# Will this change to a Trainium2 kernel pass its check?

The kernel runs 3 model parts in a row (tinyllama, hgrn, minicpm2) on the 8 cores of one Trainium2 chip. It is written with Tile and Bass and kept as a source tree under src/, which a build step joins into one file. The check builds it, runs it in the instruction-level simulator with the race detector on, and compares the outputs with a reference. The source before the change passes.

## The change

~~~diff
--- a/src/common/rows.py
+++ b/src/common/rows.py
@@ -10,6 +10,13 @@
     for h in range(2):
         out.append((lambda t, h=h: t[64 * h : 64 * h + 64, 8 * whole : 8 * whole + 4, at : at + width], rest[:, h]))
     return out
+def cut(pieces, step):
+    out = []
+    for part, src in pieces:
+        for lo in range(0, src.shape[1], step):
+            mid = slice(lo, min(lo + step, src.shape[1]))
+            out.append((lambda t, part=part, mid=mid: part(t)[:, mid], src[:, mid]))
+    return out
 def join_halves(cx, every, col, n, *after):
     v = every.rearrange("p (c h) f -> p c h f", h=2)
     cx.hold(cx.nc.scalar, *after)
--- a/src/common/stream.py
+++ b/src/common/stream.py
@@ -1,7 +1,7 @@
 from src.common.order import Mark
 class Load:
-    def __init__(self, name, shape, pieces):
-        self.name, self.shape, self.pieces = name, shape, pieces
+    def __init__(self, name, shape, pieces, calm=False):
+        self.name, self.shape, self.pieces, self.calm = name, shape, pieces, calm
         self.after, self.freed, self.mark, self.tile = [], None, None, None
     def bytes(self):
         n = 2
@@ -20,7 +20,7 @@
         self.cx, self.queue = cx, [x for x in loads if not isinstance(x, Pad)]
         self.loads = {x.name: x for x in loads if isinstance(x, Load)}
         self.sems = [cx.tc.alloc_semaphore(f"stream{k}") for k in range(self.SEMS)]
-        self.counts, self.sent = [0] * self.SEMS, 0
+        self.counts, self.sent, self.flying = [0] * self.SEMS, 0, []
         size = cx.arena.end["ring"] - cx.arena.start["ring"]
         head, live = 0, []
         for x in loads:
@@ -56,9 +56,12 @@
             for y in x.after:
                 cx.hold(nc.sync, *y.freed)
             for part, source in x.pieces:
+                if x.calm:
+                    cx.hold(nc.sync, *self.flying[:1])
                 source = source(nc.sync) if callable(source) else source
                 nc.sync.dma_start(out=part(x.tile), in_=source).then_inc(self.sems[k], 16)
                 self.counts[k] += 16
+                self.flying = [*self.flying[-1:], Mark(self.sems[k], self.counts[k])]
             x.mark = Mark(self.sems[k], self.counts[k])
     def _may_go(self, x):
         return x.mark() is not None if isinstance(x, Gate) else callable(x) or all(y.freed is not None for y in x.after)
--- a/src/hgrn/ffn_out.py
+++ b/src/hgrn/ffn_out.py
@@ -12,9 +12,6 @@
     cx.hold(nc.vector, m, s.x1[i])
     s.y1[i] = cx.dve.tick(nc.vector.tensor_tensor(p.y1[i][:], bank.f[:, 0:OWN], p.x1[:, i, :], ALU.add))
     cx.arena.wide.give(bank, s.y1[i])
-def send_rows(cx, s, *after):
-    p, tiles = s.p, []
-    for every, own in zip([*p.y0all, *p.y1all], [*p.y0, *p.y1]):
-        tiles.append((every[:], own[:]))
-    s.rows = cx.exchange.to_first("rows", tiles, *s.y0.values(), *s.y1.values(), *after)
+def send_rows(cx, name, tiles, rows, marks, *after):
+    return cx.exchange.to_first(name, [(every[:], own[:]) for every, own in zip(tiles, rows)], *marks.values(), *after)
 
--- a/src/hgrn/weights.py
+++ b/src/hgrn/weights.py
@@ -1,5 +1,5 @@
 from src.common.order import Mark
-from src.common.rows import paired, plain
+from src.common.rows import cut, paired, plain
 from src.common.stream import Load
 from src.common.types import ALU
 from src.hgrn.config import D, FF, HALF, OWN
@@ -11,7 +11,7 @@
         Load("yu_half", [128, 12, 2 * HALF], []),
         Load("yuf", [128, 12, 3 * OWN], yuf),
         Load("h_wgu", [128, 12, 2 * FF], paired(ins["w_mgate"], 0, FF, OWN) + paired(ins["w_mup"], FF, FF, OWN)),
-        Load("h_wd", [128, 4, D], plain(ins["w_mdown"])),
+        Load("h_wd", [128, 4, D], cut(plain(ins["w_mdown"]), 1), calm=True),
     ]
 def vectors(ins):
     return [("h_" + n, ins[n]) for n in ("g_a", "b_u", "b_f", "g_m")]
--- a/src/minicpm2/weights.py
+++ b/src/minicpm2/weights.py
@@ -1,5 +1,5 @@
 from src.common.order import Mark
-from src.common.rows import paired, plain
+from src.common.rows import cut, paired, plain
 from src.common.stream import Load
 from src.common.types import ALU
 from src.minicpm2.config import BLOCKS, E, FF, FF_BLOCKS, FF_ROWS, GROUPS, N, OWN, QKV
@@ -8,13 +8,15 @@
     qkv = []
     for n, lo, w in (("w_q", 0, OWN), ("w_k", OWN, E), ("w_v", OWN + E, E)):
         qkv += paired(ins[n], lo, w, OWN)
+    calm = lambda name, shape, pieces, step: Load(name, shape, cut(pieces, step), calm=True)
+    down = [(lambda t: t[:].rearrange("p (c j) n -> p c (j n)", j=FF_BLOCKS), ins["w_down"].rearrange("(c p j) n -> p c (j n)", p=FF_ROWS, j=FF_BLOCKS))]
     return [
-        Load("k3", [128, N, BLOCKS * E], cache("k_past")),
-        Load("wqkv3", [128, 12, QKV], qkv),
-        Load("v3", [128, N, BLOCKS * E], cache("v_past")),
-        Load("wo3", [64, 8 * GROUPS, OWN], plain(ins["w_o"], p=64)),
-        Load("wgu3", [128, 12, 2 * FF], paired(ins["w_gate"], 0, FF, OWN) + paired(ins["w_up"], FF, FF, OWN)),
-        Load("wd3", [FF_ROWS, 32, OWN], [(lambda t: t[:].rearrange("p (c j) n -> p c (j n)", j=FF_BLOCKS), ins["w_down"].rearrange("(c p j) n -> p c (j n)", p=FF_ROWS, j=FF_BLOCKS))]),
+        calm("k3", [128, N, BLOCKS * E], cache("k_past"), 3),
+        calm("wqkv3", [128, 12, QKV], qkv, 8),
+        calm("v3", [128, N, BLOCKS * E], cache("v_past"), 3),
+        calm("wo3", [64, 8 * GROUPS, OWN], plain(ins["w_o"], p=64), 12),
+        calm("wgu3", [128, 12, 2 * FF], paired(ins["w_gate"], 0, FF, OWN) + paired(ins["w_up"], FF, FF, OWN), 2),
+        calm("wd3", [FF_ROWS, 32, OWN], down, 2),
     ]
 def vectors(ins):
     return [("m_" + n, ins[n]) for n in ("g_a", "g_m")]
--- a/src/schedule.py
+++ b/src/schedule.py
@@ -21,10 +21,16 @@
             recurrence_feed_forward(cx, h)
         with cx.critical("decode_attention"):
             decode_attention(cx, h, m)
-        store_prompt(cx, h)
+        store_y0(cx, h)
         tc.no_sync_barrier()
-        with cx.critical("decode_feed_forward"):
-            decode_feed_forward(cx, m)
+        with cx.critical("decode_hidden"):
+            decode_hidden(cx, h, m)
+        store_y1(cx, h)
+        tc.no_sync_barrier()
+        with cx.critical("decode_last"):
+            m_ffn.ffn_out(cx, m)
+            cx.exchange.finish()
+            arrived(cx, [m.p.y2all], [m.y2all])
         cx.nc.sync.dma_start(out=outs[2][:, :], in_=m.p.y2all[:].rearrange("p c n -> p (c n)"))
 def states(cx):
     t, h, m = SimpleNamespace(), SimpleNamespace(), SimpleNamespace()
@@ -126,6 +132,7 @@
     m_entry.entry(cx, m)
     m.seen["x"] = m.xall
     m_project.clear_queries(cx, m)
+    y0_here = h_out.send_rows(cx, "y0r", h.p.y0all, h.p.y0, h.y0)
     run(keys)
     m_warm.warm_up(cx, m, 6)
     m_project.project(cx, m)
@@ -134,25 +141,25 @@
     m_warm.warm_up(cx, m, 10)
     m_values.values(cx, m)
     m_warm.warm_up(cx, m, 16)
-    h_out.send_rows(cx, h, m.mixall)
+    arrived(cx, h.p.y0all, [y0_here, m.mixall])
+def decode_hidden(cx, h, m):
     m_output.output(cx, m)
+    y1_here = h_out.send_rows(cx, "y1r", h.p.y1all, h.p.y1, h.y1, m.mixall)
     m_warm.warm_up(cx, m, 14)
-    arrived(cx, [*h.p.y0all, *h.p.y1all], [h.rows, m.x1all])
-def decode_feed_forward(cx, m):
     m_ffn.ffn_in(cx, m)
     m_warm.warm_up(cx, m, 12)
-    m_ffn.ffn_out(cx, m)
-    cx.exchange.finish()
-    arrived(cx, [m.p.y2all], [m.y2all])
+    arrived(cx, h.p.y1all, [y1_here, m.hall])
 def arrived(cx, tiles, marks):
     sp = cx.nc.sync
     cx.hold(sp, *marks)
     sp.clobber_nop([sp.lower_ap(t[:]) for t in tiles])
-def store_prompt(cx, h):
-    sp, (y0, y1, _) = cx.nc.sync, cx.outs
+def store_y0(cx, h):
+    sp, out = cx.nc.sync, cx.outs[0]
     for i in range(3):
-        rows = slice(128 * i, 128 * i + 128)
-        sp.dma_start(out=y0[rows, 0:NEXT_D].rearrange("t (c n) -> t c n", c=8), in_=h.p.y0all[i][:, :, 0:NEXT])
-        sp.dma_start(out=y0[rows, NEXT_D:].rearrange("t (c n) -> t c n", c=8), in_=h.p.y0all[i][:, :, NEXT:])
-        sp.dma_start(out=y1[rows, :], in_=h.p.y1all[i][:].rearrange("p c n -> p (c n)"))
+        rows = out[128 * i : 128 * i + 128, :]
+        sp.dma_start(out=rows[:, 0:NEXT_D].rearrange("t (c n) -> t c n", c=8), in_=h.p.y0all[i][:, :, 0:NEXT])
+        sp.dma_start(out=rows[:, NEXT_D:].rearrange("t (c n) -> t c n", c=8), in_=h.p.y0all[i][:, :, NEXT:])
+def store_y1(cx, h):
+    for i in range(3):
+        cx.nc.sync.dma_start(out=cx.outs[1][128 * i : 128 * i + 128, :], in_=h.p.y1all[i][:].rearrange("p c n -> p (c n)"))
 
~~~

## Review

Into what order of phases, critical sections and barriers in src/schedule.py does the split of decode_feed_forward fall, and what runs before and after each store?

~~~text
$ cat -n src/schedule.py | sed -n '1,80p'
1	from types import SimpleNamespace
2	from src.common.consts import Consts
3	from src.common.context import Context
4	from src.common.order import pause, run, step, weave
5	from src.common.pipes import warm
6	from src.common.stream import Gate, Stream
7	from src.common.vectors import Vectors, own_rows
8	from src.hgrn import ffn_in as h_in, ffn_out as h_out, gates as h_gates, output as h_output, plan as h_plan, weights as h_weights
9	from src.minicpm2 import cache as m_cache, entry as m_entry, ffn as m_ffn, output as m_output, plan as m_plan, project as m_project, scores as m_scores, values as m_values, warm as m_warm, weights as m_weights
10	from src.tinyllama.config import NEXT, NEXT_D
11	from src.tinyllama import attend as t_attend, entry as t_entry, ffn_in as t_in, ffn_out as t_out, output as t_output, plan as t_plan, project as t_project, weights as t_weights
12	def build(tc, ins, outs):
13	    cx = Context(tc, ins, outs)
14	    with cx.stack:
15	        t, h, m = states(cx)
16	        with cx.critical("prompt"):
17	            prompt(cx, t, h, m)
18	        with cx.critical("recurrence"):
19	            recurrence(cx, t, h)
20	        with cx.critical("recurrence_feed_forward"):
21	            recurrence_feed_forward(cx, h)
22	        with cx.critical("decode_attention"):
23	            decode_attention(cx, h, m)
24	        store_prompt(cx, h)
25	        tc.no_sync_barrier()
26	        with cx.critical("decode_feed_forward"):
27	            decode_feed_forward(cx, m)
28	        cx.nc.sync.dma_start(out=outs[2][:, :], in_=m.p.y2all[:].rearrange("p c n -> p (c n)"))
29	def states(cx):
30	    t, h, m = SimpleNamespace(), SimpleNamespace(), SimpleNamespace()
31	    ti, hi, mi = cx.inputs("tinyllama"), cx.inputs("hgrn"), cx.inputs("minicpm2")
32	    cx.consts = Consts(cx)
33	    names, pieces = own_rows(h_weights.vectors(hi) + m_weights.vectors(mi))
34	    t.vectors = h.vectors = m.vectors = Vectors(cx, "late", names, pieces, cx.nc.gpsimd)
35	    t.own = Vectors(cx, "own_g", ["g", "g+"], t_weights.own_pieces(cx, ti), cx.nc.gpsimd)
36	    t.gains = Vectors(cx, "gains", range(16), t_weights.gain_pieces(ti), cx.nc.scalar, step=4)
37	    gate = lambda d, i: Gate(lambda: d.get(i))
38	    tl, hl, ml = t_weights.loads(cx, ti), h_weights.loads(hi), m_weights.loads(mi)
39	    t.x1all, t.y0T, h.mixed, h.x1all, h.parts, m.seen = {}, {}, {}, {}, {}, {}
40	    rotary = lambda: t_weights.rotary(cx, t.p)
41	    t.mixed = {}
42	    order = [*tl[:6], rotary, *tl[6:-3], gate(t.x1all, 1), *tl[-3:], *hl[:-1], gate(h.x1all, 0), hl[-1], *ml[:4], gate(m.seen, "x"), *ml[4:]]
43	    cx.stream = Stream(cx, order)
44	    t.p = t_plan.plan(cx)
45	    h.p = h_plan.plan(cx, t.p)
46	    m.p = m_plan.plan(cx, h.p)
47	    for s, names in ((t, "r hT projected turned v qkT p_read pT_read attended mixT x1 x1_turned hid parts down y0"), (h, "prepared s x1 x1_turned hid y1")):
48	        for n in names.split():
49	            setattr(s, n, {})
50	    t.glu_done, t.next = None, h.p
51	    h.y0T, h.y0, h.trailed, h.done, h.gate_free = t.y0T, t.y0, [None, None], [None, None], [None, None]
52	    m.keys = {}
53	    return t, h, m
54	def prompt(cx, t, h, m):
55	    three = range(3)
56	    t.vectors.clear()
57	    cx.stream.advance()
58	    cx.consts.identity(t.gains.load)
59	    cx.consts.masks()
60	    cx.exchange.open()
61	    t.gains.turn()
62	    for i in three:
63	        t_entry.entry(cx, t, i)
64	    t_weights.shape_rotary(cx, t.p)
65	    t.own.load()
66	    t_weights.own_columns(cx, t.p)
67	    t.vectors.load(t.vectors.cleared)
68	    h_weights.bias(cx, h.p)
69	    m_weights.rotary(cx, m.p)
70	    projects, attends, outputs, x1s, ins, outs, t.ends = ([f(cx, t, i) for i in three] for f in (t_project.project, t_attend.attend, t_output.output, t_output.finish, t_in.ffn_in, t_out.ffn_out, t_out.finish))
71	    warm(cx, 8, t.p.hT[0][:, 0:4, :].rearrange("p k t -> p (k t)"), *t.hT[0])
72	    step(*projects[:2])
73	    run(projects[0])
74	    step(projects[2])
75	    run(projects[1])
76	    weave(attends[0], projects[2])
77	    step(attends[1], attends[1])
78	    run(outputs[0], attends[1])
79	    t.vectors.turn()
80	    t.own.turn()
~~~

Lines 22 to 28 of src/schedule.py give the old order: decode_attention, store_prompt, no_sync_barrier, decode_feed_forward, then the y2 store. Line 42 gives the stream order with a gate on h.x1all before h_wd and a gate on m.seen before wgu3 and wd3. The change also throttles stream loads with holds on marks of earlier transfers. How does src/common/stream.py allot ring memory, pick semaphores, hold the queue and let a reader wait on a load?

~~~text
$ cat -n src/common/stream.py | sed -n '1,80p'
1	from src.common.order import Mark
2	class Load:
3	    def __init__(self, name, shape, pieces):
4	        self.name, self.shape, self.pieces = name, shape, pieces
5	        self.after, self.freed, self.mark, self.tile = [], None, None, None
6	    def bytes(self):
7	        n = 2
8	        for x in self.shape[1:]:
9	            n *= x
10	        return -(-n // 32) * 32
11	class Pad:
12	    def __init__(self, size):
13	        self.size = size
14	class Gate:
15	    def __init__(self, mark):
16	        self.mark = mark
17	class Stream:
18	    SEMS = 14
19	    def __init__(self, cx, loads):
20	        self.cx, self.queue = cx, [x for x in loads if not isinstance(x, Pad)]
21	        self.loads = {x.name: x for x in loads if isinstance(x, Load)}
22	        self.sems = [cx.tc.alloc_semaphore(f"stream{k}") for k in range(self.SEMS)]
23	        self.counts, self.sent = [0] * self.SEMS, 0
24	        size = cx.arena.end["ring"] - cx.arena.start["ring"]
25	        head, live = 0, []
26	        for x in loads:
27	            if isinstance(x, Pad):
28	                head += x.size
29	            if not isinstance(x, Load):
30	                continue
31	            if head + x.bytes() > size:
32	                head = 0
33	            lo, hi = head, head + x.bytes()
34	            x.after = [y for a, b, y in live if a < hi and lo < b]
35	            left = [(a, min(b, lo), y) for a, b, y in live if a < lo] + [(max(a, hi), b, y) for a, b, y in live if b > hi]
36	            live = left + [(lo, hi, x)]
37	            x.tile = cx.arena.tile("ring", x.name, x.shape, at=lo)
38	            head = hi
39	    def advance(self):
40	        cx, nc = self.cx, self.cx.nc
41	        while self.queue and self._may_go(self.queue[0]):
42	            x = self.queue.pop(0)
43	            if isinstance(x, Gate):
44	                cx.hold(nc.sync, x.mark())
45	                continue
46	            if callable(x):
47	                x()
48	                continue
49	            if not x.pieces:
50	                x.mark = [m for y in x.after for m in y.freed]
51	                continue
52	            k = self.sent % self.SEMS
53	            self.sent += 1
54	            if self.counts[k]:
55	                cx.hold(nc.sync, Mark(self.sems[k], self.counts[k]))
56	            for y in x.after:
57	                cx.hold(nc.sync, *y.freed)
58	            for part, source in x.pieces:
59	                source = source(nc.sync) if callable(source) else source
60	                nc.sync.dma_start(out=part(x.tile), in_=source).then_inc(self.sems[k], 16)
61	                self.counts[k] += 16
62	            x.mark = Mark(self.sems[k], self.counts[k])
63	    def _may_go(self, x):
64	        return x.mark() is not None if isinstance(x, Gate) else callable(x) or all(y.freed is not None for y in x.after)
65	    def get(self, name):
66	        self.advance()
67	        x = self.loads[name]
68	        assert x.mark is not None, f"{name} has not been sent for"
69	        return x.tile, x.mark
70	    def free(self, name, *marks):
71	        self.loads[name].freed = marks
72	        self.advance()
~~~

Lines 52 to 62 of src/common/stream.py put all pieces of a load on one semaphore. Hazards: H1, calm waits on a count while a later transfer on it flies; H2, stream waits blocking sync; H3, sends and receivers split in two; H4, y0all and y1all memory; H5, the new critical boundaries. What does Mark in src/common/order.py carry?

~~~text
$ cat -n src/common/order.py | sed -n '1,80p'
1	from collections import namedtuple
2	Mark = namedtuple("Mark", "sem value section", defaults=(None,))
3	class Progress:
4	    def __init__(self, cx, name):
5	        self.cx, self.sem, self.count = cx, cx.tc.alloc_semaphore(name), 0
6	    def tick(self, inst):
7	        inst.then_inc(self.sem, 1)
8	        self.count += 1
9	        return self.now()
10	    def now(self):
11	        return Mark(self.sem, self.count, self.cx.section) if self.count else None
12	class Holds:
13	    def __init__(self, cx):
14	        self.cx, self.passed = cx, {}
15	    def __call__(self, engine, *marks):
16	        for m in marks:
17	            if m is None or m.section not in (None, self.cx.section):
18	                continue
19	            key = engine.engine, m.sem.name, m.section
20	            if self.passed.get(key, 0) < m.value:
21	                engine.wait_ge(m.sem, m.value)
22	                self.passed[key] = m.value
23	def run(*stages):
24	    for s in stages:
25	        for _ in s:
26	            pass
27	def step(*stages):
28	    for s in stages:
29	        next(s, None)
30	def pause(gaps):
31	    for _ in range(gaps):
32	        yield
33	def weave(main, *others):
34	    left = list(others)
35	    for _ in main:
36	        while left:
37	            if next(left[0], left) is left:
38	                left.pop(0)
39	                continue
40	            break
41	    run(*left)
~~~

The old single send was named by h.rows, and the arrival waited for it. The change makes two to_first sends. Where do to_first, ends, finish and open of the exchange stand in src/, and who calls them?

~~~text
$ grep -rnE 'to_first|exchange|def (ends|finish|open|hold|critical)' src
src/minicpm2/output.py:18:    s.x1all = cx.exchange.gather("x13", p.xall[1][:], p.xm[1][:], end, stat)
src/minicpm2/values.py:34:    s.mixall = cx.exchange.gather("mix3", p.mixall[:], p.mix[:].rearrange("p g i c -> p (g i c)"), end)
src/minicpm2/ffn.py:28:    s.hall = cx.exchange.gather("hid3", p.hall[:], p.hT[:], end)
src/minicpm2/ffn.py:39:    s.y2all = cx.exchange.gather("y2", p.y2all[:], p.y2[:], end)
src/minicpm2/entry.py:24:    s.xall = cx.exchange.gather("x3", p.xall[0][:], p.xm[0][:], end, stat)
src/schedule.py:60:    cx.exchange.open()
src/schedule.py:101:    part = cx.exchange.ends("part")
src/schedule.py:105:    h.msg_free, h.flow_free = cx.exchange.ends("y0"), [t.y0[2]]
src/schedule.py:110:    out = lambda i, slot, *before: h_out.ffn_out(cx, h, i, slot, *cx.exchange.ends(*before))
src/schedule.py:111:    weave(ins[0], h_output.output(cx, h, 2, 0, *cx.exchange.ends("s0")), pause(4), h.x1s[1])
src/schedule.py:145:    cx.exchange.finish()
src/common/reduce.py:26:    return cx.exchange.scatter(name, every[:], stage[:].rearrange("p c n -> p (c n)"), *ends)
src/common/exchange.py:21:    def to_first(self, name, tiles, *after):
src/common/exchange.py:34:    def open(self):
src/common/exchange.py:38:    def ends(self, *kinds):
src/common/exchange.py:40:    def finish(self):
src/common/context.py:3:from src.common.exchange import Exchange
src/common/context.py:12:        self.exchange = Exchange(self)
src/common/context.py:22:    def critical(self, name):
src/common/context.py:30:    def hold_pool(self, *marks):
src/tinyllama/ffn_out.py:13:    s.parts[i] = yield from send_partial(cx, f"part{i}", p.stage[slot], p.parts[i], groups_of(NEXT, REST), hid, rows, *here, s.hid[i], s.attended[2], *cx.exchange.ends("mix"))
src/tinyllama/ffn_out.py:18:def finish(cx, s, i):
src/tinyllama/ffn_out.py:28:    s.y0T[i] = cx.exchange.gather(f"y0t{i}", s.next.y0T[i][:], p.y0m[i][:], out, stat)
src/tinyllama/output.py:10:    s.mixed[i] = yield from send_partial(cx, f"mix{i}", p.stage[i % 2], p.mixed[i], groups_of(NEXT, REST), lhs, [w[:, k, :] for k in range(2)], here, s.mixT[i], *cx.exchange.ends(f"mix{i - 2}"))
src/tinyllama/output.py:13:def finish(cx, s, i):
src/tinyllama/output.py:25:    s.x1all[i] = cx.exchange.gather(f"x1{i}", p.x1all[i][:], p.x1m[i][:], end, stat)
src/hgrn/ffn_out.py:9:def finish(cx, s, i):
src/hgrn/ffn_out.py:19:    s.rows = cx.exchange.to_first("rows", tiles, *s.y0.values(), *s.y1.values(), *after)
src/hgrn/output.py:13:def finish(cx, s, i):
src/hgrn/output.py:32:    s.x1all[i] = cx.exchange.gather(f"x1_2{i}", p.x1all[i][:], p.x1m[i][:], end, stat, s.x1m_clear)
~~~

Line 17 of src/common/order.py drops a mark that carries the name of another section. The new decode_hidden sends y1 under the marks of h.y1, a further hazard, H6. Which queue, semaphores, target and waits does src/common/exchange.py give to_first, gather and finish?

~~~text
$ cat -n src/common/exchange.py | sed -n '1,80p'
1	from concourse.replica_groups import get_cc_xor_peer_info
2	from src.common.order import Mark
3	from src.common.types import F32, I32
4	NODE = 128
5	class Exchange:
6	    ARRIVALS = 16
7	    def __init__(self, cx):
8	        self.cx, self.sent = cx, []
9	    def gather(self, name, every, mine, *after):
10	        return self._send(name, every, mine, after, repeat="R p f -> S p R f")
11	    def scatter(self, name, every, mine, *after):
12	        return self._send(name, every, mine, after, rearrange="R p (S f) -> S p R f")
13	    def _send(self, name, every, mine, after, **pattern):
14	        cx, pool = self.cx, self.cx.nc.gpsimd
15	        arrived, done = (cx.tc.alloc_semaphore(f"{name}_{end}") for end in ("in", "out"))
16	        cx.hold(pool, *after)
17	        pool.remote_dma_broadcast_einops(every.bitcast(I32), mine.bitcast(I32), remote_sem=arrived, local_sem=done, **pattern)
18	        end = Mark(done, pool.remote_dma_broadcast_local_sem_inc)
19	        self.sent.append((name, end))
20	        return Mark(arrived, self.ARRIVALS)
21	    def to_first(self, name, tiles, *after):
22	        cx, pool = self.cx, self.cx.nc.gpsimd
23	        arrived, done = (cx.tc.alloc_semaphore(f"{name}_{end}") for end in ("in", "out"))
24	        cx.hold(pool, *after)
25	        for arm in pool.switch_core_id(n=NODE):
26	            routes = [get_cc_xor_peer_info(arm.logical - arm.logical % 8 + r, r) for r in range(8)]
27	            total, mine = len(tiles) * sum(x.peer_dma_mask.bit_count() for x in routes), routes[arm.logical % 8]
28	            for every, own in tiles:
29	                pool.remote_dma(every[:, arm.logical % 8, :], own, remote_sem=arrived, local_sem=done, pid=mine.peer_pid, routing_id=mine.peer_routing_id, dma_engine_mask=mine.peer_dma_mask)
30	            pool.wait_ge(done, len(tiles) * mine.peer_dma_mask.bit_count())
31	            if arm.logical % 8:
32	                pool.sem_inc(arrived, total)
33	        return Mark(arrived, total)
34	    def open(self):
35	        cx, t = self.cx, self.cx.consts.minus_half
36	        every = cx.arena.tile("const", "hello", [128, 8, 1], F32)
37	        self.opened = self.gather("hello", every[:], t[:], cx.consts.half_ready)
38	    def ends(self, *kinds):
39	        return [end for name, end in self.sent if name.startswith(kinds)]
40	    def finish(self):
41	        self.cx.hold(self.cx.nc.gpsimd, self.opened, *self.ends(""))
~~~

Lines 57 to 62 of src/common/stream.py and the change put several transfers on one semaphore before a wait on an intermediate count, which is H1. How do the docs describe several DMAs on one semaphore, or a race on it?

~~~text
$ grep -rnE 'DMA completion semaphores|(same|one|shared?|sharing) (a )?semaphore|semaphore.* race|race.*semaphore|race detector' docs
(library or docs, not printed)
~~~

Still open is how the detector treats a wait for a count while a later transfer flies on that semaphore, which is H1. Where in lib/concourse does the interpreter or its stubs describe race detection for semaphores and DMA increments?

~~~text
$ grep -rnE 'race.?detect|RaceDetect|semaphore.{0,60}\brace|\brace.{0,60}semaphore|in-flight.*increment|increment.*in flight' lib/concourse
(library or docs, not printed)
~~~

The docs grep pointed to docs/trainium-docs/engines/05-dma-engines.md line 152, which likely treats two transfers in flight on one semaphore, the state that calm makes in H1. Does the page state an exception, such as one queue keeping order?

~~~text
$ cat -n docs/trainium-docs/engines/05-dma-engines.md | sed -n '142,165p'
(library or docs, not printed)
~~~

The docs page at line 152 gives no exception for a shared queue: increments of a later transfer can fill an earlier count. The library grep pointed to lib/concourse/race_detector.pyi. H1 would show as a race if this detector reports a wait on a count with a later transfer in flight on that semaphore. What does the stub say about semaphore increments and waits?

~~~text
$ cat -n lib/concourse/race_detector.pyi | sed -n '1,80p'
(library or docs, not printed)
~~~

race_detector.pyi lines 41 and 42 list SemaphoreRace as a kind of reported race without its condition. H5 and H6 turn on critical sections, for which docs/SKILL.md line 168 pointed to docs/trainium-docs/programming-models/02-tile.md. What waits at entry and exit does the page give such sections?

~~~text
$ cat -n docs/trainium-docs/programming-models/02-tile.md | sed -n '112,182p'
(library or docs, not printed)
~~~

For a section opened with done=, lines 153 and 156 of the Tile page put a body instruction behind prior uses of its own operands, and a remote DMA behind prior uses of every tensor in the body; if the sections here are opened so, marks skipped by section, H6, are likely covered. Lines 21 to 33 of src/common/exchange.py show that a to_first sender waits for its given marks and nothing that says the first core has finished with the target bytes. For H4, which lines use mixed, y0all, y1all or parts, and which share y0's bytes?

~~~text
$ grep -rnE 'mixed|y0all|y1all|"mix"|p\.parts' src
src/schedule.py:39:    t.x1all, t.y0T, h.mixed, h.x1all, h.parts, m.seen = {}, {}, {}, {}, {}, {}
src/schedule.py:41:    t.mixed = {}
src/schedule.py:140:    arrived(cx, [*h.p.y0all, *h.p.y1all], [h.rows, m.x1all])
src/schedule.py:155:        sp.dma_start(out=y0[rows, 0:NEXT_D].rearrange("t (c n) -> t c n", c=8), in_=h.p.y0all[i][:, :, 0:NEXT])
src/schedule.py:156:        sp.dma_start(out=y0[rows, NEXT_D:].rearrange("t (c n) -> t c n", c=8), in_=h.p.y0all[i][:, :, NEXT:])
src/schedule.py:157:        sp.dma_start(out=y1[rows, :], in_=h.p.y1all[i][:].rearrange("p c n -> p (c n)"))
src/common/arena.py:7:    "mix": 12288,
src/tinyllama/ffn_out.py:13:    s.parts[i] = yield from send_partial(cx, f"part{i}", p.stage[slot], p.parts[i], groups_of(NEXT, REST), hid, rows, *here, s.hid[i], s.attended[2], *cx.exchange.ends("mix"))
src/tinyllama/ffn_out.py:20:    bank, m = add_parts(cx, p.parts[i], slice(0, T), s.parts[i])
src/tinyllama/output.py:10:    s.mixed[i] = yield from send_partial(cx, f"mix{i}", p.stage[i % 2], p.mixed[i], groups_of(NEXT, REST), lhs, [w[:, k, :] for k in range(2)], here, s.mixT[i], *cx.exchange.ends(f"mix{i - 2}"))
src/tinyllama/output.py:15:    bank, m = add_parts(cx, p.mixed[i], slice(0, T), s.mixed[i])
src/tinyllama/plan.py:27:    p.mixed = [tile("mix", f"mixed{i}", [128, 8, 256]) for i in three]
src/tinyllama/plan.py:29:    p.parts = [tile("parts", f"parts{i}", [128, 8, 256]) for i in three]
src/hgrn/ffn_out.py:8:    s.parts[i] = yield from send_partial(cx, f"half{i}", p.stage[slot], p.parts[i], groups_of(OWN), hid, [w[:, k, :] for k in range(BLOCKS)], here, s.hid[i], *free)
src/hgrn/ffn_out.py:11:    bank, m = add_parts(cx, p.parts[i], slice(0, T), s.parts[i])
src/hgrn/ffn_out.py:17:    for every, own in zip([*p.y0all, *p.y1all], [*p.y0, *p.y1]):
src/hgrn/output.py:10:    s.mixed[i] = yield from send_partial(cx, f"s{i}", p.stage[slot], p.mixed[i], groups_of(OWN), lhs, [w[:, 0, :], w[0:HALF, 1, :]], here, *s.s[i], *free)
src/hgrn/output.py:21:    bank, m = add_parts(cx, p.mixed[i], slice(0, T), s.mixed[i])
src/hgrn/plan.py:9:    p.mixed = [tile("parts", f"mixed2_{i}", [128, 8, 192], at=4096 * i) for i in three]
src/hgrn/plan.py:11:    p.parts = [tile("parts", f"parts2_{i}", [128, 8, 192], at=4096 * i) for i in three]
src/hgrn/plan.py:12:    p.y0all, p.y1all = before.mixed, p.parts
~~~

Line 12 of src/hgrn/plan.py puts y0all on the first layer's mixed and y1all on parts. H1 also turns on hgrn loads: h_wd is cut into pieces one deep along its second dimension while h_wgu ahead of it is not calm. What shapes and pieces does src/hgrn/weights.py give those loads, and how many transfers does h_wd become?

~~~text
$ cat -n src/hgrn/weights.py | sed -n '1,22p'
1	from src.common.order import Mark
2	from src.common.rows import paired, plain
3	from src.common.stream import Load
4	from src.common.types import ALU
5	from src.hgrn.config import D, FF, HALF, OWN
6	def loads(ins):
7	    yuf = [x for j, n in enumerate(("w_y", "w_u", "w_f")) for x in paired(ins[n], OWN * j, OWN, OWN)]
8	    out = [(lambda t: t[:, 0, :], ins["w_o"][0:128, :]), (lambda t: t[0:HALF, 1, :], ins["w_o"][128:OWN, :])]
9	    return [
10	        Load("wo2", [128, 2, D], out),
11	        Load("yu_half", [128, 12, 2 * HALF], []),
12	        Load("yuf", [128, 12, 3 * OWN], yuf),
13	        Load("h_wgu", [128, 12, 2 * FF], paired(ins["w_mgate"], 0, FF, OWN) + paired(ins["w_mup"], FF, FF, OWN)),
14	        Load("h_wd", [128, 4, D], plain(ins["w_mdown"])),
15	    ]
16	def vectors(ins):
17	    return [("h_" + n, ins[n]) for n in ("g_a", "b_u", "b_f", "g_m")]
18	def bias(cx, p):
19	    sem = cx.tc.alloc_semaphore("b_o2_in")
20	    cx.nc.gpsimd.dma_start(out=p.b_o[:], in_=cx.inputs("hgrn")["b_o"][:].partition_broadcast(128)).then_inc(sem, 16)
21	    p.b_o_in = Mark(sem, 16)
22	def forget_bias(cx, s):
~~~

Lines 9 to 14 of src/hgrn/weights.py give h_wd shape [128, 4, D], so cut by 1 makes four transfers, one semaphore. The detector's stub did not show SemaphoreRace's exact condition. A reader of area mix stands at src/tinyllama/output.py line 15. Does the check report the intermediate wait?

## Verdict

1. The change cuts decode loads and h_wd into small transfers, limits them to two in flight, and splits the prompt rows into two sends and an extra section.
2. Before, lines 52 to 62 of src/common/stream.py put a load's pieces on one semaphore; waits used a final total (line 62) or, before reuse, the full count (line 55).
3. Now sync, before piece 2 of h_wd (four pieces, src/hgrn/weights.py line 14), waits for piece 0's count while piece 1 is in flight on that semaphore. The DMA page, line 152, says increments of the later transfer can fill that count. The first hold can likewise name h_wgu's last but one piece. The calm decode loads bring more such waits. No queue exception was read.
4. H2: these waits name transfers already issued on sync, so no cycle was seen.
5. H3, H4: y0all is mixed in area mix (src/tinyllama/plan.py line 27), read in src/tinyllama/output.py line 15; the first core's later gathers likely order that read before the early send. y1 still follows mixall.
6. H5, H6: for sections opened with done=, Tile page lines 153 and 156 put body accesses and remote DMAs behind prior uses of their tensors, which likely covers the marks that order.py line 17 drops; no_sync_barrier stays before each new section.
7. Weightiest is step 3: likely a SemaphoreRace. The detector's exact condition was not read and stays open.

Forecast: semaphore race.

## The check

~~~text
tile_stack_tinyllama_hgrn_minicpm2.py: 45 modules, 1518 lines
E   concourse.bass_interp.WorkerRaceCondition: Worker process crashed during simulation: 1 (exit code 1), 2 (exit code 1), 3 (exit code 1), 4 (exit code 1), 7 (exit code 1), 8 (exit code 1)
E   Worker 1 raised bass_rust.SemaphoreRace: SP (I-5907) waits for semaphore $105 stream0 >= 96, which can be met by SP (I-1120) (incremented it to 32), SP (I-1121) (incremented it to 48), SP (I-1122) (incremented it to 64), SP (I-1123) (incremented it to 80), SP (I-1124) (incremented it to 96) and also by SP (I-1121) (incremented it to 48), SP (I-1122) (incremented it to 64), SP (I-1123) (incremented it to 80), SP (I-1124) (incremented it to 96), SP (I-1125) (incremented it to 112): on hardware the wait may pass after either.
E   (The other workers' errors are in this exception's `raised`, and on stderr.)
1 failed
~~~

## Finding the cause

The message shows six increments that bring stream0 to 32 through 112, and a wait for 96 that the one to 112 can help meet. A cure with one semaphore per slot gives a load two marks. How do readers in src/ use the mark of a load?

~~~text
$ grep -rnE '\bhere\b|\broom\b|\.get\(.*\)\[|stream\.loads' src
src/minicpm2/warm.py:4:    w, here = cx.stream.get("wqkv3")
src/minicpm2/warm.py:5:    warm(cx, count, w[:, 0, 0:QKV], here)
src/minicpm2/output.py:7:    w, here = cx.stream.get("wo3")
src/minicpm2/output.py:10:    m = cx.pe.tick(chain(cx, bank.f[0:N, 0:OWN], [(x[:, k // GROUPS, N * (k % GROUPS) : N * (k % GROUPS) + N], w[:, k, :]) for k in range(8 * GROUPS)], {0: [*free, here, s.mixall]}))
src/minicpm2/values.py:6:    v, here = cx.stream.get("v3")
src/minicpm2/values.py:19:    cx.hold(nc.tensor, *free, end, here, s.v)
src/minicpm2/project.py:11:    w, here = cx.stream.get("wqkv3")
src/minicpm2/project.py:17:    m = cx.pe.tick(chain(cx, bank.f[0:N, 0:QKV], [(t, w[:, k, :]) for k, t in enumerate(operand(x))], {0: [*free, here, s.xall], 8: [joined]}))
src/minicpm2/ffn.py:10:    w, here = cx.stream.get("wgu3")
src/minicpm2/ffn.py:17:        m = cx.pe.tick(chain(cx, bank.f[0:N, 0:FF], [(t, w[:, k, FF * h : FF * h + FF]) for k, t in enumerate(operand(x))], {0: [*free, here, s.x1all], 8: [joined]}))
src/minicpm2/ffn.py:31:    w, here = cx.stream.get("wd3")
src/minicpm2/ffn.py:33:    m = cx.pe.tick(chain(cx, bank.f[0:N, 0:OWN], [(p.hall[:, k // FF_BLOCKS, N * (k % FF_BLOCKS) : N * (k % FF_BLOCKS) + N], w[:, k, :]) for k in range(8 * FF_BLOCKS)], {0: [*free, here, s.hall]}))
src/minicpm2/cache.py:8:    k, here = cx.stream.get("k3")
src/minicpm2/cache.py:11:        bank, m = turn(cx, blocks, here)
src/common/consts.py:20:        here = self.load(self.eye32, np.eye(128))
src/common/consts.py:26:        cx.hold(nc.vector, here)
src/common/consts.py:30:        here = self.load(self.mask32, np.where(t[None, :] > t[:, None], MASKED, 0.0))
src/common/consts.py:32:        cx.hold(nc.vector, here)
src/tinyllama/ffn_out.py:11:    here = [mark for _, mark in w]
src/tinyllama/ffn_out.py:13:    s.parts[i] = yield from send_partial(cx, f"part{i}", p.stage[slot], p.parts[i], groups_of(NEXT, REST), hid, rows, *here, s.hid[i], s.attended[2], *cx.exchange.ends("mix"))
src/tinyllama/output.py:8:    w, here = cx.stream.get("wo")
src/tinyllama/output.py:10:    s.mixed[i] = yield from send_partial(cx, f"mix{i}", p.stage[i % 2], p.mixed[i], groups_of(NEXT, REST), lhs, [w[:, k, :] for k in range(2)], here, s.mixT[i], *cx.exchange.ends(f"mix{i - 2}"))
src/tinyllama/project.py:11:        w, here = cx.stream.get(n)
src/tinyllama/project.py:12:        waits[0].append(here)
src/tinyllama/ffn_in.py:6:    half, room = cx.stream.get("gu_half")
src/tinyllama/ffn_in.py:8:        w, here = cx.stream.get(n)
src/tinyllama/ffn_in.py:9:        cx.hold_pool(here, *room)
src/tinyllama/ffn_in.py:15:    w, here = cx.stream.get(("w_gate", "w_up")[b % 2])
src/tinyllama/ffn_in.py:17:    return (lambda k: w[:, k, c : c + 128]), here
src/tinyllama/ffn_in.py:27:        block, here = _block(cx, s, b)
src/tinyllama/ffn_in.py:29:        waits = [*free, here, arrived]
src/tinyllama/entry.py:7:    x, here = cx.stream.get(f"x{i}")
src/tinyllama/entry.py:12:        bank, m = turn(cx, [(lambda h, k=k: h[:, 128 * k : 128 * k + 128], x[:, c : c + 512 - STEP + 1 : STEP]) for k, c in enumerate(cols)], here)
src/tinyllama/entry.py:19:    squared = squares(cx, p.wide_junk[:], x[:], ss, here)
src/hgrn/ffn_out.py:6:    w, here = cx.stream.get("h_wd")
src/hgrn/ffn_out.py:8:    s.parts[i] = yield from send_partial(cx, f"half{i}", p.stage[slot], p.parts[i], groups_of(OWN), hid, [w[:, k, :] for k in range(BLOCKS)], here, s.hid[i], *free)
src/hgrn/gates.py:7:    w, here = cx.stream.get("yuf")
src/hgrn/gates.py:8:    half, room = cx.stream.get("yu_half")
src/hgrn/gates.py:10:        cx.hold_pool(here, *room)
src/hgrn/gates.py:19:    w, here = cx.stream.get("yuf")
(45 lines in all)
~~~

The output quoted the report of worker 1 only and left the others to stderr. Each of the six named workers may have raised the same report or another. Which SemaphoreRace, RaceCondition or refusal lines does check.log print?

~~~text
$ grep -rnE 'Race|waits for semaphore|[Uu]ninitialized|conflicting' check.log
29:bass_rust.SemaphoreRace: SP (I-5907) waits for semaphore $105 stream0 >= 96, which can be met by SP (I-1120) (incremented it to 32), SP (I-1121) (incremented it to 48), SP (I-1122) (incremented it to 64), SP (I-1123) (incremented it to 80), SP (I-1124) (incremented it to 96) and also by SP (I-1121) (incremented it t
43:bass_rust.SemaphoreRace: SP (I-5907) waits for semaphore $105 stream0 >= 96, which can be met by SP (I-1120) (incremented it to 32), SP (I-1121) (incremented it to 48), SP (I-1122) (incremented it to 64), SP (I-1123) (incremented it to 80), SP (I-1124) (incremented it to 96) and also by SP (I-1121) (incremented it t
57:bass_rust.SemaphoreRace: SP (I-5907) waits for semaphore $105 stream0 >= 96, which can be met by SP (I-1120) (incremented it to 32), SP (I-1121) (incremented it to 48), SP (I-1122) (incremented it to 64), SP (I-1123) (incremented it to 80), SP (I-1124) (incremented it to 96) and also by SP (I-1121) (incremented it t
71:bass_rust.SemaphoreRace: SP (I-5907) waits for semaphore $105 stream0 >= 96, which can be met by SP (I-1120) (incremented it to 32), SP (I-1121) (incremented it to 48), SP (I-1122) (incremented it to 64), SP (I-1123) (incremented it to 80), SP (I-1124) (incremented it to 96) and also by SP (I-1121) (incremented it t
85:bass_rust.SemaphoreRace: SP (I-5907) waits for semaphore $105 stream0 >= 96, which can be met by SP (I-1120) (incremented it to 32), SP (I-1121) (incremented it to 48), SP (I-1122) (incremented it to 64), SP (I-1123) (incremented it to 80), SP (I-1124) (incremented it to 96) and also by SP (I-1121) (incremented it t
99:bass_rust.SemaphoreRace: SP (I-5907) waits for semaphore $105 stream0 >= 96, which can be met by SP (I-1120) (incremented it to 32), SP (I-1121) (incremented it to 48), SP (I-1122) (incremented it to 64), SP (I-1123) (incremented it to 80), SP (I-1124) (incremented it to 96) and also by SP (I-1121) (incremented it t
113:E   concourse.bass_interp.WorkerRaceCondition: Worker process crashed during simulation: 1 (exit code 1), 2 (exit code 1), 3 (exit code 1), 4 (exit code 1), 7 (exit code 1), 8 (exit code 1)
114:E   Worker 1 raised bass_rust.SemaphoreRace: SP (I-5907) waits for semaphore $105 stream0 >= 96, which can be met by SP (I-1120) (incremented it to 32), SP (I-1121) (incremented it to 48), SP (I-1122) (incremented it to 64), SP (I-1123) (incremented it to 80), SP (I-1124) (incremented it to 96) and also by SP (I-11
~~~

check.log gives the same report on each printed worker, and the calm readers pass here among other marks to chain, turn, warm, hold or send_partial. Do those helpers hand marks on to cx.hold whole, or does some line take a mark's fields?

~~~text
$ grep -rnE 'def (chain|turn|warm|send_partial|hold_pool)|\.hold\(|\.sem\b|\.value\b|\.section\b|max\(.*mark|set\(' src/common
src/common/norm.py:3:    cx.hold(cx.nc.scalar, cx.squared, *after)
src/common/norm.py:8:    cx.hold(nc.vector, *after)
src/common/norm.py:16:    cx.hold(nc.vector, *after)
src/common/norm.py:22:    cx.hold(nc.tensor, *free, cx.consts.ready, *after)
src/common/norm.py:24:    cx.hold(nc.scalar, m)
src/common/reduce.py:7:def send_partial(cx, name, stage, every, groups, lhs, weights, *after):
src/common/reduce.py:11:        cx.hold(pe, *free, *after)
src/common/reduce.py:18:            cx.hold(nc.vector, m, *after)
src/common/reduce.py:21:            cx.hold(nc.scalar, m, *after)
src/common/reduce.py:30:    cx.hold(pe, *free, arrived, cx.consts.ready)
src/common/stream.py:44:                cx.hold(nc.sync, x.mark())
src/common/stream.py:55:                cx.hold(nc.sync, Mark(self.sems[k], self.counts[k]))
src/common/stream.py:57:                cx.hold(nc.sync, *y.freed)
src/common/stream.py:60:                    cx.hold(nc.sync, *self.flying[:1])
src/common/order.py:5:        self.cx, self.sem, self.count = cx, cx.tc.alloc_semaphore(name), 0
src/common/order.py:7:        inst.then_inc(self.sem, 1)
src/common/order.py:11:        return Mark(self.sem, self.count, self.cx.section) if self.count else None
src/common/order.py:17:            if m is None or m.section not in (None, self.cx.section):
src/common/order.py:19:            key = engine.engine, m.sem.name, m.section
src/common/order.py:20:            if self.passed.get(key, 0) < m.value:
src/common/order.py:21:                engine.wait_ge(m.sem, m.value)
src/common/order.py:22:                self.passed[key] = m.value
src/common/rows.py:22:    cx.hold(cx.nc.scalar, *after)
src/common/consts.py:22:        cx.dve.tick(nc.vector.memset(self.half[:], 0.5))
src/common/consts.py:23:        self.half_ready = cx.dve.tick(nc.vector.memset(self.minus_half[:], -0.5))
src/common/consts.py:24:        cx.hold(nc.scalar, self.half_ready)
src/common/consts.py:26:        cx.hold(nc.vector, here)
src/common/consts.py:32:        cx.hold(nc.vector, here)
src/common/rope.py:5:    cx.hold(nc.vector, *after)
src/common/rope.py:10:    cx.hold(nc.vector, a, read)
src/common/vectors.py:10:        self.cleared = self.cx.pool.tick(self.cx.nc.gpsimd.memset(self.stage[:], 0.0))
src/common/vectors.py:13:        self.cx.hold(self.engine, *after)
src/common/vectors.py:19:    def turn(self):
src/common/vectors.py:22:        cx.hold(nc.tensor, *free, self.mark, cx.consts.ready)
src/common/vectors.py:26:        cx.hold(nc.scalar, m)
src/common/pipes.py:2:def warm(cx, count, rhs, *after):
src/common/pipes.py:4:    cx.hold(cx.nc.tensor, *free, *after)
src/common/pipes.py:8:def chain(cx, out, pairs, waits=None):
src/common/pipes.py:12:            cx.hold(pe, *waits[k])
src/common/pipes.py:18:        cx.hold(pe, *(then if last else ()))
(62 lines in all)
~~~

The messages show one wait and no other kind of report. What do lines 36 to 70 of src/common/stream.py now hold, with calm and flying in place?

~~~text
$ cat -n src/common/stream.py | sed -n '36,76p'
36	            live = left + [(lo, hi, x)]
37	            x.tile = cx.arena.tile("ring", x.name, x.shape, at=lo)
38	            head = hi
39	    def advance(self):
40	        cx, nc = self.cx, self.cx.nc
41	        while self.queue and self._may_go(self.queue[0]):
42	            x = self.queue.pop(0)
43	            if isinstance(x, Gate):
44	                cx.hold(nc.sync, x.mark())
45	                continue
46	            if callable(x):
47	                x()
48	                continue
49	            if not x.pieces:
50	                x.mark = [m for y in x.after for m in y.freed]
51	                continue
52	            k = self.sent % self.SEMS
53	            self.sent += 1
54	            if self.counts[k]:
55	                cx.hold(nc.sync, Mark(self.sems[k], self.counts[k]))
56	            for y in x.after:
57	                cx.hold(nc.sync, *y.freed)
58	            for part, source in x.pieces:
59	                if x.calm:
60	                    cx.hold(nc.sync, *self.flying[:1])
61	                source = source(nc.sync) if callable(source) else source
62	                nc.sync.dma_start(out=part(x.tile), in_=source).then_inc(self.sems[k], 16)
63	                self.counts[k] += 16
64	                self.flying = [*self.flying[-1:], Mark(self.sems[k], self.counts[k])]
65	            x.mark = Mark(self.sems[k], self.counts[k])
66	    def _may_go(self, x):
67	        return x.mark() is not None if isinstance(x, Gate) else callable(x) or all(y.freed is not None for y in x.after)
68	    def get(self, name):
69	        self.advance()
70	        x = self.loads[name]
71	        assert x.mark is not None, f"{name} has not been sent for"
72	        return x.tile, x.mark
73	    def free(self, name, *marks):
74	        self.loads[name].freed = marks
75	        self.advance()
~~~

A load with two marks would pass through turn in the cache code. What does src/minicpm2/cache.py do with the mark from k3, and does it use it once or again for each step?

~~~text
$ cat -n src/minicpm2/cache.py | sed -n '1,30p'
1	from src.common.pipes import turn
2	from src.common.types import ACT
3	from src.minicpm2.config import BLOCKS, E, PAIRS, PAST
4	def keys_of(k, i):
5	    return k[:, 2 * i : 2 * i + 2, :].rearrange("p c n -> p (c n)")
6	def turn_keys(cx, s):
7	    nc = cx.nc
8	    k, here = cx.stream.get("k3")
9	    for i in range(PAIRS):
10	        blocks = [(lambda h, j=j, c=c: h[64 * c : 64 * c + 64, 128 * j : 128 * j + 128], k[:, 2 * i + c, E * j : E * j + E]) for c in range(2) for j in range(BLOCKS)]
11	        bank, m = turn(cx, blocks, here)
12	        if i % 2:
13	            cx.hold(nc.vector, m)
14	            s.keys[i] = cx.dve.tick(nc.vector.tensor_copy(keys_of(k, i), bank.h[:, 0:PAST]))
15	        else:
16	            cx.hold(nc.scalar, m)
17	            s.keys[i] = cx.act.tick(nc.scalar.activation(keys_of(k, i), bank.h[:, 0:PAST], ACT.Copy))
18	        cx.arena.small.give(bank, s.keys[i])
19	        if i < PAIRS - 1:
20	            yield
~~~

The helpers printed, among them chain, warm and send_partial, hand marks to cx.hold, and line 17 of order.py takes a mark's fields. Lines 52 to 65 of stream.py hold one semaphore per load. Does a patch with two semaphores per calm load and a hold that takes a list pass the check?

Worker 1 reports that SP waits for stream0 >= 96 while the transfer that raises it to 112 may help to meet that wait. The six increments to 32 through 112 are those of one six-piece load, likely h_wgu with three pieces from each of two paired calls. It is not calm, but line 64 of src/common/stream.py records the pieces of every load, so flying then holds its fifth and sixth. At the first piece of h_wd, line 60 holds that intermediate count with the sixth piece possibly in flight. The change set this off with flying and its hold. The same lines go on to wait for piece j-2 of a calm load while piece j-1 is in flight on one semaphore, because line 52 gives a load a single one.

~~~diff
--- a/src/common/order.py
+++ b/src/common/order.py
@@ -14,6 +14,9 @@
         self.cx, self.passed = cx, {}
     def __call__(self, engine, *marks):
         for m in marks:
+            if isinstance(m, list):
+                self(engine, *m)
+                continue
             if m is None or m.section not in (None, self.cx.section):
                 continue
             key = engine.engine, m.sem.name, m.section
--- a/src/common/stream.py
+++ b/src/common/stream.py
@@ -49,20 +49,22 @@
             if not x.pieces:
                 x.mark = [m for y in x.after for m in y.freed]
                 continue
-            k = self.sent % self.SEMS
-            self.sent += 1
-            if self.counts[k]:
-                cx.hold(nc.sync, Mark(self.sems[k], self.counts[k]))
+            slots = [(self.sent + i) % self.SEMS for i in range(2 if x.calm else 1)]
+            self.sent += len(slots)
+            for k in slots:
+                if self.counts[k]:
+                    cx.hold(nc.sync, Mark(self.sems[k], self.counts[k]))
             for y in x.after:
                 cx.hold(nc.sync, *y.freed)
-            for part, source in x.pieces:
+            for j, (part, source) in enumerate(x.pieces):
+                k = slots[j % len(slots)]
                 if x.calm:
                     cx.hold(nc.sync, *self.flying[:1])
                 source = source(nc.sync) if callable(source) else source
                 nc.sync.dma_start(out=part(x.tile), in_=source).then_inc(self.sems[k], 16)
                 self.counts[k] += 16
-                self.flying = [*self.flying[-1:], Mark(self.sems[k], self.counts[k])]
-            x.mark = Mark(self.sems[k], self.counts[k])
+                self.flying = [*(self.flying[-1:] if x.calm else []), Mark(self.sems[k], self.counts[k])]
+            x.mark = [Mark(self.sems[k], self.counts[k]) for k in slots]
     def _may_go(self, x):
         return x.mark() is not None if isinstance(x, Gate) else callable(x) or all(y.freed is not None for y in x.after)
     def get(self, name):
~~~

The check likely passes: each awaited stream count is then the whole count so far of its semaphore, two calm transfers still fly together, and readers wait for both semaphores. A reader that takes a mark's fields outside the printed lines would be the likeliest failure.

~~~text
tile_stack_tinyllama_hgrn_minicpm2.py: 45 modules, 1523 lines
Relative error of output 0 in the simulator: 4.346e-03
Relative error of output 1 in the simulator: 6.054e-03
Relative error of output 2 in the simulator: 5.971e-03
1 passed
~~~

The fix was run again with one part left out at a time (lines of the changed kernel):
- src/common/order.py:17: needed; without it: E   AttributeError: 'list' object has no attribute 'section'
- src/common/stream.py:52: needed; without it: E   NameError: name 'slots' is not defined
- src/common/stream.py:58: needed; without it: E   concourse.bass_interp.WorkerRaceCondition: Worker process crashed during simulation: 1 (exit code 1), 2 (exit code 1), 3 (exit code 1), 4 (exit code 1), 5 (exit code 1), 6 (exit code 1), 7 (exit c
- src/common/stream.py:64: needed; without it: E   concourse.bass_interp.WorkerRaceCondition: Worker process crashed during simulation: 1 (exit code 1), 2 (exit code 1), 3 (exit code 1), 4 (exit code 1), 5 (exit code 1), 6 (exit code 1), 8 (exit c

## Why

The changed src/common/stream.py made SP wait, before each piece of a calm load, for the older of the two latest stream transfers, although all pieces of a load shared one semaphore. The failing run raised SemaphoreRace: SP waited for stream0 >= 96, which the increment to 112 could help meet. The message names no load; six increments fit h_wgu, its fifth piece awaited before h_wd's first. The check passed with two alternating semaphores per calm load and only the latest mark kept after other loads' pieces. With the patch's part at line 58 or 64 left out, it ended in WorkerRaceCondition. In these runs, SP's wait on a stream semaphore failed where a later increment of it was already issued, and held where it asked for the whole count issued so far.

Read before the verdict: src/schedule.py:1-80, src/common/stream.py:1-80, src/common/order.py:1-80, src/common/exchange.py:1-80, docs/trainium-docs/engines/05-dma-engines.md:142-165, lib/concourse/race_detector.pyi:1-80, docs/trainium-docs/programming-models/02-tile.md:112-182, src/hgrn/weights.py:1-22.
